# Will this change to a Trainium2 kernel pass its check?

The kernel runs 4 model parts in a row (lintf, samvit, mingru, tinystar) on the 8 cores of one Trainium2 chip. It is written with Tile and Bass and kept as a source tree under src/, which a build step joins into one file. The check builds it, runs it in the instruction-level simulator with the race detector on, and compares the outputs with a reference. The source before the change passes.

## The change

~~~diff
--- a/src/lintf/mlp.py
+++ b/src/lintf/mlp.py
@@ -27,7 +27,7 @@
     p.act.engine.preload_act_table(FN.Gelu_apprx_tanh)
     spin(p, 4, 6)
     h2 = norm(p, x1)
-    p.stream.through("s.own", after=h2[0])
+    p.stream.through("s.wv", after=h2[0])
     hid = up_gelu(p, t("l.hid"), t("l.h2T"), t("l.up"), t("l.cols"), C.BIAS_UP, (0, 1, 2, 3), h2, [p.stream.mark("l.up0", "l.up1", "l.up2", "l.up3")] * 4)
     steps = [(t("l.hid")[:, j, :], t("l.down")[:, j, :], hid[j], p.stream.mark(f"l.down{j // 8}")) for j in range(16)]
     m = chain(p, bank.ap, [bias_row(p, t("l.rows"), C.ROW_DOWN, ALL, 128)] + steps, bank.free, part="next")
--- a/src/samvit/attend.py
+++ b/src/samvit/attend.py
@@ -47,7 +47,7 @@
     v = chain(p, vb.ap[:, 0:384], rows_by(t("s.hT"), t("s.wv"), slice(0, 384)) + [bias_row(p, t("s.rows"), C.ROW_V, slice(0, 384), 128)])
     v = p.dve.after(v).tensor_copy(t("s.v"), vb.ap[:, 0:384].rearrange("p (h f) -> p h f", h=6))
     vb.free = v
-    p.stream.through("t.kn", after=q)
+    p.stream.through("s.up2", after=hT[0])
     return [q, k], v
 def stage(p, side):
     return project(p, norm(p, side))
--- a/src/samvit/mlp.py
+++ b/src/samvit/mlp.py
@@ -44,7 +44,7 @@
     x1 = projected(p, heads)
     spin(p, 4, 6)
     h2, xh = norm(p, x1)
-    p.stream.through("m.wo", after=h2[0])
+    p.stream.through("t.kn", after=h2[0])
     hid = up_gelu(p, t("s.hid"), t("s.h2T"), t("s.up"), t("s.cols"), C.BIAS_UP, (0, 1, 6, 7), h2, [p.stream.mark("s.up0", "s.up1", "s.up2")] * 3)
     for c, out in enumerate(halves(p, PARTIAL)):
         steps = [bias_row(p, t("s.half"), C.ROW_DOWN, C.COLS[c], 128)]
--- a/src/schedule.py
+++ b/src/schedule.py
@@ -29,7 +29,7 @@
     m_own, m_late = m_loads.batches(p)
     vec, kn, vn, t_first, t_late = t_loads.batches(p, core)
     p.stream.add_first(first[:2] + m_own[:1] + [vec])
-    for batches in (first[2:], [kn], second, m_own[1:], m_late, t_first, [vn], t_late):
+    for batches in (first[2:], second, m_own[1:], [kn], m_late, t_first, [vn], t_late):
         p.stream.add(batches)
 def run(tc, ins, outs):
     with ExitStack() as stack, tc.manual_schedule():
@@ -51,7 +51,7 @@
             y = l_mlp.stage(p, l_mix.stage(p, k, states))
             warm.spin(p, 0, 10)
             rows = exchange.swap(p, "rows", t("l.pair")[:, 0, :], t("l.pair")[:, 1, :], y)
-            p.stream.through("s.up2", after=rows.here)
+            p.stream.through("s.far", after=rows.here)
         with p.section("samvit"):
             s_attend.prepare(p)
             qk, v = s_attend.stage(p, side)
~~~

## Review

The change reorders the batches in src/schedule.py and moves four stream.through points. Which files and lines define the stream, its through, add and mark functions, and where are they called?

~~~text
$ grep -rnE 'stream|def through|def mark|def add' src
src/tinystar/query.py:39:    p.stream.through("t.down", after=hT)
src/tinystar/query.py:76:        p.bank[bank].free = p.act.after(m, p.stream.mark("t.vn")).copy(dst, src)
src/tinystar/mlp.py:12:    m = turned_product(p, p.bank[1], t("t.wo"), [(k, t("t.mT")[:, k, :]) for k in range(6)], B, 6, [mT, p.stream.mark("t.wo")])
src/tinystar/mlp.py:29:    hid = up_gelu(p, t("t.hid"), x, t("t.up"), t("t.cols"), C.BIAS_UP, (0, 1, 2), h2s.there, [p.stream.mark("t.up")] * 3, per_bank=1)
src/tinystar/mlp.py:32:        steps = [(t("t.sel"), t("t.x1")[:, C.COLS[c]]), bias_row(p, t("t.eighth"), C.ROW_DOWN, C.COLS[c], C.TOTAL)] + [(t("t.hid")[:, j, :], t("t.down")[:, j, C.COLS[c]], hid[j], p.stream.mark("t.down")) for j in range(3)]
src/tinystar/loads.py:3:from src.common.stream import Batch
src/tinystar/attend.py:41:            lane = p.pe.after(m, p.stream.mark("t.vn"), v if j == 5 else None, p.bank[MIX].free)
src/samvit/mlp.py:23:        x1 = chain(p, out, [(other[:, k, :], t("s.far")[:, k, C.COLS[c]]) for k in range(3)], [heads.there, p.stream.mark("s.far")], part="next")
src/samvit/mlp.py:47:    p.stream.through("m.wo", after=h2[0])
src/samvit/mlp.py:48:    hid = up_gelu(p, t("s.hid"), t("s.h2T"), t("s.up"), t("s.cols"), C.BIAS_UP, (0, 1, 6, 7), h2, [p.stream.mark("s.up0", "s.up1", "s.up2")] * 3)
src/samvit/mlp.py:51:        steps += [(t("s.hid")[:, j, :], t("s.down")[:, j, C.COLS[c]], hid[j], p.stream.mark(f"s.down{j // 6}")) for j in range(12)]
src/samvit/loads.py:2:from src.common.stream import Batch
src/samvit/attend.py:50:    p.stream.through("t.kn", after=q)
src/schedule.py:31:    p.stream.add_first(first[:2] + m_own[:1] + [vec])
src/schedule.py:33:        p.stream.add(batches)
src/schedule.py:38:        p.stream.add(l_loads.batches(p))
src/schedule.py:42:            p.stream.through("l.up0")
src/schedule.py:45:            p.stream.through("t.vec")
src/schedule.py:50:            p.stream.through("l.down1", after=states.here)
src/schedule.py:54:            p.stream.through("s.up2", after=rows.here)
src/schedule.py:61:            p.stream.through("s.down1", after=heads.here)
src/schedule.py:65:            p.stream.through("m.gate", after=halves.here)
src/schedule.py:71:            p.stream.through("m.up", after=pieces.here)
src/schedule.py:75:            p.stream.through("m.down", after=trail.here)
src/schedule.py:82:            p.stream.through("t.vn")
src/schedule.py:89:            p.stream.hold(h2s.here)
src/common/stream.py:14:    def add(self, batches):
src/common/stream.py:16:    def add_first(self, batches):
src/common/stream.py:18:    def through(self, name, after=None):
src/common/stream.py:40:    def mark(self, *names):
src/common/thin.py:10:def add_rows(p, outs, src, mark):
src/common/program.py:4:from src.common.stream import Stream
src/common/program.py:20:        self.stream = Stream(self)
src/common/program.py:33:            self.stream.begin()
src/common/program.py:36:            self.stream.finish(done)
src/mingru/mlp.py:32:    p.stream.through("t.wv", after=h2)
src/mingru/mlp.py:38:                m = chain(p, p.bank[b].ap[:, n * rows : n * rows + rows], [(w[:, k, j * 128 : j * 128 + 128], t("m.h2T")[:, k, :]) for k in range(4)], [h2, p.stream.mark("m.gate", "m.up"), p.bank[b].free])
src/mingru/mlp.py:43:    steps = [(j, t("m.hid")[:, j, :], hid[j // 4], p.stream.mark("m.down")) for j in range(12)]
src/mingru/loads.py:1:from src.common.stream import Batch
src/mingru/scan.py:15:    mf, mu, my = chain(p, f, over(t("m.wf")), [pieces.there, p.stream.mark("m.wf", "m.wu", "m.wy"), [p.bank[b].free for b in (4, 5, 6)]]), chain(p, u, over(t("m.wu"))), chain(p, y, over(t("m.wy")))
(51 lines in all)
~~~

The definitions lie in src/common/stream.py at lines 14, 16, 18 and 40. What do through and mark do when a batch is already sent or not yet sent, and which queue and waits does a batch get?

~~~text
$ cat -n src/common/stream.py | sed -n '1,75p'
1	from src.common.lanes import Mark
2	RING = 24
3	class Batch:
4	    def __init__(self, name, loads, queue="sync"):
5	        self.name, self.loads, self.queue = name, loads, queue
6	class Stream:
7	    def __init__(self, program):
8	        self.nc = program.nc
9	        self.ring = [program.tc.alloc_semaphore(f"load{i}") for i in range(RING)]
10	        self.order, self.issued = [], 0
11	        self.begin()
12	    def begin(self):
13	        self.count, self.live, self.done = [0] * RING, {}, []
14	    def add(self, batches):
15	        self.order += batches
16	    def add_first(self, batches):
17	        self.order[:0] = batches
18	    def through(self, name, after=None):
19	        self.hold(after)
20	        while True:
21	            batch = self.order.pop(0)
22	            self.issue(batch)
23	            if batch.name == name:
24	                return
25	    def hold(self, mark):
26	        if mark is not None:
27	            self.nc.sync.wait_ge(mark.sem, mark.count)
28	    def issue(self, batch):
29	        slot = self.issued % RING
30	        self.issued += 1
31	        engine = getattr(self.nc, batch.queue)
32	        if self.count[slot]:
33	            engine.wait_ge(self.ring[slot], self.count[slot])
34	        for dst, src in batch.loads:
35	            engine.dma_start(out=dst, in_=src).then_inc(self.ring[slot], 16)
36	        self.count[slot] += 16 * len(batch.loads)
37	        mark = self.live[batch.name] = Mark(self.ring[slot], self.count[slot])
38	        self.done += [(mark, dst) for dst, _ in batch.loads]
39	        return mark
40	    def mark(self, *names):
41	        return [self.live.get(n) for n in names]
42	    def finish(self, done):
43	        for mark, ap in self.done:
44	            t = ap.tensor
45	            done.setdefault((mark.sem, mark.count), []).append(t[tuple(slice(None) for _ in t.shape)])
~~~

Through (lines 18-24) pops and issues batches until the named one, on an empty order pop fails, and mark (line 41) yields None for a batch not yet issued, so a wait can vanish without an error. In which order does src/schedule.py add batches and call through?

~~~text
$ cat -n src/schedule.py | sed -n '1,80p'
1	from contextlib import ExitStack
2	from src.common import consts, exchange, outputs, slots, warm
3	from src.common.program import Program
4	from src.lintf import attend as l_attend
5	from src.lintf import loads as l_loads
6	from src.lintf import mix as l_mix
7	from src.lintf import mlp as l_mlp
8	from src.lintf import plan as l_plan
9	from src.mingru import loads as m_loads
10	from src.mingru import mlp as m_mlp
11	from src.mingru import plan as m_plan
12	from src.mingru import scan as m_scan
13	from src.mingru import windows as m_windows
14	from src.samvit import attend as s_attend
15	from src.samvit import loads as s_loads
16	from src.samvit import mlp as s_mlp
17	from src.samvit import plan as s_plan
18	from src.samvit import scores as s_scores
19	from src.tinystar import attend as t_attend
20	from src.tinystar import keys as t_keys
21	from src.tinystar import loads as t_loads
22	from src.tinystar import mlp as t_mlp
23	from src.tinystar import plan as t_plan
24	from src.tinystar import query as t_query
25	from src.tinystar import total as t_total
26	PLAN = [*consts.PLAN, *slots.PLAN, *l_plan.PLAN, *s_plan.PLAN, *m_plan.PLAN, *t_plan.PLAN]
27	def fill(p, core):
28	    first, second = s_loads.batches(p, core)
29	    m_own, m_late = m_loads.batches(p)
30	    vec, kn, vn, t_first, t_late = t_loads.batches(p, core)
31	    p.stream.add_first(first[:2] + m_own[:1] + [vec])
32	    for batches in (first[2:], [kn], second, m_own[1:], m_late, t_first, [vn], t_late):
33	        p.stream.add(batches)
34	def run(tc, ins, outs):
35	    with ExitStack() as stack, tc.manual_schedule():
36	        p = Program(tc, ins, outs, PLAN, stack)
37	        t, nc = p.t, p.nc
38	        p.stream.add(l_loads.batches(p))
39	        side = nc.vector.snap(nc.vector.partition_id() // 4)
40	        p.gathered = slots.gathered(p)
41	        with p.section("lintf"):
42	            p.stream.through("l.up0")
43	            core = nc.sync.partition_id()
44	            fill(p, core)
45	            p.stream.through("t.vec")
46	            consts.make(p)
47	            nc.gpsimd.remote_dma_hostgen_rebase()
48	            k, mine = l_attend.stage(p)
49	            states = exchange.gather(p, "states", t("l.states"), t("l.mine").rearrange("p j f -> p (j f)"), mine)
50	            p.stream.through("l.down1", after=states.here)
51	            y = l_mlp.stage(p, l_mix.stage(p, k, states))
52	            warm.spin(p, 0, 10)
53	            rows = exchange.swap(p, "rows", t("l.pair")[:, 0, :], t("l.pair")[:, 1, :], y)
54	            p.stream.through("s.up2", after=rows.here)
55	        with p.section("samvit"):
56	            s_attend.prepare(p)
57	            qk, v = s_attend.stage(p, side)
58	            m_windows.prepare(p)
59	            mT = s_scores.stage(p, qk, v)
60	            heads = exchange.swap(p, "heads", t("s.other"), t("s.mT").rearrange("p j r -> p (j r)"), mT)
61	            p.stream.through("s.down1", after=heads.here)
62	            s_mlp.early(p, mT)
63	            part = s_mlp.stage(p, heads)
64	            halves = exchange.scatter(p, "halves", t("s.halves"), t("s.part"), part, "R (m S j) c -> S (R m j) c", m=4, j=4)
65	            p.stream.through("m.gate", after=halves.here)
66	        with p.section("mingru"):
67	            m_scan.prepare(p)
68	            t_keys.turn(p, range(0, 12), (4, 5, 6, 7), t_keys.double(p))
69	            piece, y1 = m_windows.stage(p, None)
70	            pieces = exchange.gather(p, "pieces", t("m.pieces"), t("m.piece").rearrange("p k r -> p (k r)"), piece)
71	            p.stream.through("m.up", after=pieces.here)
72	            warm.spin(p, 1, 18)
73	            g = m_scan.stage(p, pieces)
74	            trail = exchange.scatter(p, "trail", t("m.gT"), t("m.g"), g)
75	            p.stream.through("m.down", after=trail.here)
76	            m_mlp.early(p)
77	            warm.spin(p, 1, 12)
78	            m_mlp.stage(p, trail)
79	            exchange.to_first(p, "outs", [(p.gathered["y0"], t("l.pair")[:, 1, :]), (p.gathered["y1"], t("m.y1"))], y1)
80	        with p.section("tinystar"):
~~~

The file src/common/stream.py also shows a ring of 24 semaphores, a batch waiting on its engine for the slot's previous count only where that count is not 0 (lines 32-33). Which batches, destinations and queues does src/samvit/loads.py define, and in which order are they returned?

~~~text
$ cat -n src/samvit/loads.py | sed -n '1,60p'
1	from concourse import bass
2	from src.common.stream import Batch
3	from src.common.vectors import tall_loads, tiled, wide_loads
4	from src.samvit import config as C
5	def batches(p, core):
6	    i, t = (lambda n: p.ins["samvit_" + n]), p.t
7	    w = lambda name, src: Batch("s." + name, list(zip((t("s." + name)[:, 0:4, :], t("s." + name)[:, 4:6, :]), tiled(i(src), joined=True))))
8	    half = core // 4
9	    halves = i("w_o").rearrange("(a k p) n -> a p k n", a=2, p=128)
10	    pick = lambda a: halves[bass.ds(a, 1), :, :, :].rearrange("a p k n -> (a p) k n")
11	    up, down = tiled(i("w_up")), i("w_down").rearrange("(k p) n -> p k n", p=128)
12	    first = [
13	        Batch("s.vec", wide_loads([i(n) for n in C.WIDE], t("s.wide")) + tall_loads([i(n) for n in C.TALL], t("s.tall"))),
14	        Batch("s.rows", wide_loads([i(n) for n in C.ROWS], t("s.rows"))),
15	        Batch("s.hank", [(t("s.hank"), bass.AP(i("pos_bias").tensor, 384, [[1, 128], [1023, 6], [1, 128]]))]),
16	        w("wq", "w_q"),
17	        w("wk", "w_k"),
18	        w("wv", "w_v"),
19	        Batch("s.own", [(t("s.own"), pick(half))]),
20	        Batch("s.far", [(t("s.far"), pick(1 - half))]),
21	        *[Batch(f"s.up{c}", [(t("s.up")[:, 2 * c : 2 * c + 2, :], up[:, 2 * c : 2 * c + 2, :])]) for c in range(3)],
22	    ]
23	    return first, [
24	        *[Batch(f"s.down{c}", [(t("s.down")[:, 6 * c : 6 * c + 6, :], down[:, 6 * c : 6 * c + 6, :])]) for c in range(2)],
25	    ]
~~~

With the change, s.own and s.far come after rows.here, s.up0 to s.up2 after hT[0], and t.kn leaves after the whole of m_own[1:] instead of before s.down0. The change moves through to hT[0] in project and leaves the other waits of src/samvit/attend.py as they are. What are hT, q and k there, which marks do the readers wait on, and is hT[0] a mark?

~~~text
$ cat -n src/samvit/attend.py | sed -n '1,60p'
1	from concourse import bass
2	from src.common.isa import ALU, FN
3	from src.common.mm import bias_row, chain, cols_by, rows_by
4	from src.common.norm import centred, statistics
5	from src.common.turn import bf16, scaled, turn
6	from src.common.vectors import JOINED, REPEATED, SIX, columns
7	from src.common.warm import spin
8	from src.samvit import config as C
9	EVEN, ODD = 5, 6
10	Q_BANKS, K_BANKS = (2, 3, 7), (0, 1, 2)
11	def prepare(p):
12	    t = p.t
13	    p.act.engine.preload_act_table(FN.Exp)
14	    parts = [(t("s.wide"), JOINED), (t("s.wide"), SIX), (t("s.tall"), [slice(0, 128)])]
15	    p.cols_s = columns(p, t("s.cols"), parts, 7, None, p.act)
16	    p.dve.tensor_scalar(t("s.half")[:2, :], t("s.rows")[:2, :], 0.5, None, ALU.mult)
17	    for par, b in enumerate((EVEN, ODD)):
18	        chain(p, p.bank[b].ap[:, 0:384], [(t("flip"), t("s.hank")[:, par::2, :])], part="first")
19	def norm(p, side):
20	    t, cols = p.t, p.t("s.cols")
21	    x = t("s.x").rearrange("p a f -> p (a f)")
22	    m = p.dve.tensor_copy(t("s.x"), t("l.pair")[:, bass.ds(side, 1), :])
23	    spin(p, 4, 2, m)
24	    root = statistics(p, x, C.CHUNKS, t("stat"), t("mean"), t("root")[:, 0:1], C.EPS, m)
25	    xn = centred(p, t("s.xn")[:, 0:512], x, t("mean"), t("root")[:, 0:1], root)
26	    turned = turn(p, t("s.xn")[:, 0:512], (0, 1), (REPEATED[0:3], REPEATED[3:6]), xn)
27	    marks = []
28	    for lane, bank in ((p.dve, 0), (p.act, 1)):
29	        for n in range(3):
30	            i = 3 * bank + n
31	            m = scaled(p, lane, t("s.hT")[:, i, :], bf16(p.bank[bank])[:, n * 128 : n * 128 + 128],
32	                       C.column(cols, C.TILES_A, i, C.GAIN_A), C.column(cols, C.TILES_A, i, C.BIAS_A), [turned[bank], p.cols_s])
33	        p.bank[bank].free = m
34	        marks.append(m)
35	    return marks
36	def project(p, hT):
37	    t, cols = p.t, p.t("s.cols")
38	    vb = p.bank[4]
39	    for j in range(3):
40	        s = slice(j * 128, j * 128 + 128)
41	        qb, kb = p.bank[Q_BANKS[j]], p.bank[K_BANKS[j]]
42	        q = chain(p, qb.ap[:, 0:128], cols_by(t("s.hT"), t("s.wq"), s), [hT, qb.free])
43	        q = p.dve.after(q).tensor_scalar(t("s.qT")[:, j, :], qb.ap[:, 0:128], cols[:, C.BIAS_Q + j : C.BIAS_Q + j + 1], C.SCALE, ALU.add, ALU.mult)
44	        k = chain(p, kb.ap[:, 0:128], cols_by(t("s.hT"), t("s.wk"), s), kb.free)
45	        k = p.act.after(k).activation(t("s.kT")[:, j, :], kb.ap[:, 0:128], FN.Identity, bias=cols[:, C.BIAS_K + j : C.BIAS_K + j + 1])
46	        qb.free, kb.free = q, k
47	    v = chain(p, vb.ap[:, 0:384], rows_by(t("s.hT"), t("s.wv"), slice(0, 384)) + [bias_row(p, t("s.rows"), C.ROW_V, slice(0, 384), 128)])
48	    v = p.dve.after(v).tensor_copy(t("s.v"), vb.ap[:, 0:384].rearrange("p (h f) -> p h f", h=6))
49	    vb.free = v
50	    p.stream.through("t.kn", after=q)
51	    return [q, k], v
52	def stage(p, side):
53	    return project(p, norm(p, side))
~~~

hT is a list of two marks, of bank 0 and bank 1. The list of callers showed that src/samvit/mlp.py line 48 takes the marks of s.up0 to s.up2 and line 23 that of s.far. Which tiles does this file read, with which waits, before and after the moved through?

~~~text
$ cat -n src/samvit/mlp.py | sed -n '1,65p'
1	from src.common.gelu import up_gelu
2	from src.common.isa import ALU, FN
3	from src.common.mm import bias_row, chain
4	from src.common.norm import centred_halves, statistics
5	from src.common.turn import bf16, scaled, turn
6	from src.common.vectors import SIX
7	from src.common.warm import spin
8	from src.samvit import config as C
9	RESIDUAL, PARTIAL = 1, 2
10	def halves(p, pair):
11	    return [p.pairs[pair][:, 0, :], p.pairs[pair][:, 1, 0:256]]
12	def early(p, mT):
13	    t, x = p.t, p.t("s.x").rearrange("p a f -> p (a f)")
14	    for c, out in enumerate(halves(p, RESIDUAL)):
15	        cols = C.COLS[c]
16	        steps = [(t("ident"), x[:, C.CHUNKS[c]]), bias_row(p, t("s.rows"), C.ROW_O, cols, 128)]
17	        steps += [(t("s.mT")[:, k, :], t("s.own")[:, k, cols], mT) for k in range(3)]
18	        chain(p, out, steps, [p.bank[2].free, p.bank[3].free], part="first")
19	def projected(p, heads):
20	    t = p.t
21	    other = t("s.other").rearrange("p (k r) -> p k r", k=3)
22	    for c, out in enumerate(halves(p, RESIDUAL)):
23	        x1 = chain(p, out, [(other[:, k, :], t("s.far")[:, k, C.COLS[c]]) for k in range(3)], [heads.there, p.stream.mark("s.far")], part="next")
24	    return x1
25	def norm(p, x1):
26	    t, cols = p.t, p.t("s.cols")
27	    row = p.pairs[RESIDUAL][:, :, :].rearrange("p a f -> p (a f)")[:, 0:768]
28	    root = statistics(p, row, C.COLS, t("stat"), t("mean"), t("root")[:, 0:1], C.EPS, x1)
29	    xn = centred_halves(p, t("s.xn"), p.pairs[RESIDUAL][:, :, :], t("mean"), t("root")[:, 0:1], t("root")[:, 1:2], root)
30	    turned = turn(p, t("s.xn"), (0, 6), (SIX[0:3], SIX[3:6]), xn)
31	    marks = []
32	    for lane, bank, m0, first in ((p.dve, 0, turned[0], 0), (p.act, 6, turned[1], 3)):
33	        for n in range(3):
34	            k = first + n
35	            m = scaled(p, lane, t("s.h2T")[:, k, :], bf16(p.bank[bank])[:, n * 128 : n * 128 + 128],
36	                       C.column(cols, C.TILES_M, k, C.GAIN_M), C.column(cols, C.TILES_M, k, C.BIAS_M), m0)
37	        p.bank[bank].free = m
38	        marks.append(m)
39	    xh = p.act.after(xn).activation(t("s.xh"), row, FN.Copy, scale=0.5)
40	    return marks, xh
41	def stage(p, heads):
42	    t = p.t
43	    p.act.engine.preload_act_table(FN.Gelu_apprx_tanh)
44	    x1 = projected(p, heads)
45	    spin(p, 4, 6)
46	    h2, xh = norm(p, x1)
47	    p.stream.through("m.wo", after=h2[0])
48	    hid = up_gelu(p, t("s.hid"), t("s.h2T"), t("s.up"), t("s.cols"), C.BIAS_UP, (0, 1, 6, 7), h2, [p.stream.mark("s.up0", "s.up1", "s.up2")] * 3)
49	    for c, out in enumerate(halves(p, PARTIAL)):
50	        steps = [bias_row(p, t("s.half"), C.ROW_DOWN, C.COLS[c], 128)]
51	        steps += [(t("s.hid")[:, j, :], t("s.down")[:, j, C.COLS[c]], hid[j], p.stream.mark(f"s.down{j // 6}")) for j in range(12)]
52	        m = chain(p, out, steps, p.bank[4 + c].free)
53	        m = p.dve.after(m, xh).tensor_tensor(t("s.part")[:, C.COLS[c]], out, t("s.xh")[:, C.COLS[c]], ALU.add)
54	    return m
~~~

The key tile t.kn is loaded later now, and src/schedule.py line 68 calls t_keys.turn in the mingru section. Which wait does src/tinystar/keys.py put before its reads of t.kn?

~~~text
$ cat -n src/tinystar/keys.py | sed -n '1,60p'
1	from src.common.turn import bf16
2	def turn(p, seqs, banks, ready=None):
3	    t = p.t
4	    for n, b in enumerate(seqs):
5	        bank = p.bank[banks[n % len(banks)]]
6	        dst = bf16(bank)[:, 0:384]
7	        for i in range(3):
8	            lane = p.pe.after(ready, bank.free)
9	            src = t("t.kn")[:, b, 2 * i : 2 * i + 2, :].rearrange("p j e -> p (j e)")
10	            m = (lane if i == 2 else lane.quiet).transpose(dst[:, i * 128 : i * 128 + 128], src, t("ident"))
11	        out = t("t.kT")[:, b, :, :].rearrange("p i n -> p (i n)")
12	        bank.free = p.dve.after(m).tensor_copy(out, dst) if n % 2 else p.act.after(m).copy(out, dst)
13	def double(p):
14	    t = p.t
15	    return p.dve.tensor_copy(t("t.kn")[64:128, :, 5, :], t("t.kn")[0:64, :, 5, :])
~~~

Readers of s.wq, s.wk, s.wv and s.own in src/samvit and of t.kn in src/tinystar/keys.py take no load mark, so something wider must order them. What do section, begin and finish in src/common/program.py do at a section border?

~~~text
$ cat -n src/common/program.py | sed -n '1,80p'
1	from contextlib import contextmanager
2	from src.common.arena import Arena
3	from src.common.lanes import EPOCH, Lane
4	from src.common.stream import Stream
5	class Bank:
6	    def __init__(self, ap):
7	        self.ap, self.free = ap, None
8	class Program:
9	    def __init__(self, tc, ins, outs, plan, stack):
10	        self.tc, self.nc = tc, tc.nc
11	        nc = tc.nc
12	        self.ins = {k: v[tuple(slice(None) for _ in v.shape)] for k, v in ins.items()}
13	        self.outs = [v[:, :] for v in outs]
14	        engines = dict(pe=nc.tensor, act=nc.scalar, dve=nc.vector, pool=nc.gpsimd)
15	        self.lanes = {k: Lane(k, e, tc.alloc_semaphore("lane_" + k)) for k, e in engines.items()}
16	        self.pe, self.act, self.dve, self.pool = (self.lanes[k] for k in engines)
17	        self.arena = Arena(tc, plan, stack)
18	        self.pairs = self.arena.pairs
19	        self.bank = [Bank(self.pairs[i // 2][:, i % 2, :]) for i in range(8)]
20	        self.stream = Stream(self)
21	        self.entered = False
22	    def t(self, name):
23	        return self.arena.ap(name)
24	    @contextmanager
25	    def section(self, name):
26	        done = {}
27	        EPOCH[0] += 1
28	        with self.tc.tile_critical(name=name, done=done):
29	            for lane in self.lanes.values():
30	                lane.begin()
31	            for bank in self.bank:
32	                bank.free = None
33	            self.stream.begin()
34	            self.finished, self.foreign = {}, []
35	            yield
36	            self.stream.finish(done)
37	            for sem, count, ap in self.foreign:
38	                done.setdefault((sem, count), []).append(whole(ap))
39	            for lane in self.lanes.values():
40	                assert lane.covered, f"{name}: the last instructions of {lane.name} raise nothing"
41	                if lane.count:
42	                    late = [whole(a) for n, a in lane.touched.items() if n not in self.finished]
43	                    done.setdefault((lane.sem, lane.count), []).extend(late)
44	            for tensor, mark in self.finished.values():
45	                done.setdefault((mark.sem, mark.count), []).append(tensor)
46	    def finish(self, ap, mark):
47	        self.finished[ap.tensor.name] = (whole(ap), mark)
48	def whole(ap):
49	    t = ap.tensor
50	    return t[tuple(slice(None) for _ in t.shape)]
~~~

The batch order around t.kn depends on the batches of mingru. Which batches make up m_own and m_late in src/mingru/loads.py, and is m.wo the last of m_own?

~~~text
$ cat -n src/mingru/loads.py | sed -n '1,40p'
1	from src.common.stream import Batch
2	from src.common.vectors import tall_loads, tiled
3	from src.mingru import config as C
4	def batches(p):
5	    i, t = (lambda n: p.ins["mingru_" + n]), p.t
6	    plain = lambda name, src: Batch("m." + name, [(t("m." + name), i(src).rearrange("(k p) n -> p k n", p=128))])
7	    w = lambda name, src: Batch("m." + name, [(t("m." + name), tiled(i(src)))])
8	    row = lambda n: i(n).rearrange("(a n) -> a n", a=1)
9	    small = Batch("m.vec", tall_loads([i("b_u"), i("b_f")], t("m.vec")) + [
10	        (t("m.rows"), row("b_o")),
11	        (t("m.ga"), row("g_a").to_broadcast([C.OWN, C.WIDTH])),
12	        (t("m.gm"), row("g_m").to_broadcast([C.ROWS, C.WIDTH])),
13	    ])
14	    own = [small, w("wf", "w_f"), w("wu", "w_u"), w("wy", "w_y"), plain("wo", "w_o")]
15	    return own, [w("gate", "w_mgate"), w("up", "w_mup"), plain("down", "w_mdown")]
~~~

m.wo is the last of m_own (src/mingru/loads.py line 14), and samvit now issues s.up0 to s.up2 before their marks are taken. Open hazard: does up_gelu in src/common/gelu.py apply the load marks before its first read of s.up?

~~~text
$ cat -n src/common/gelu.py | sed -n '1,60p'
1	from src.common.isa import FN
2	PER_BANK = 4
3	def up_gelu(p, hid, xT, w, cols, bias, ring, ready, landed, per_bank=PER_BANK):
4	    tiles, rows, deep = hid.shape[1], hid.shape[2], xT.shape[1]
5	    marks = []
6	    for g in range(0, tiles, per_bank):
7	        bank = p.bank[ring[(g // per_bank) % len(ring)]]
8	        mine = range(g, min(g + per_bank, tiles))
9	        for j in mine:
10	            for k in range(deep):
11	                lane = p.pe.after(ready, landed[g // per_bank], bank.free)
12	                last = j == mine[-1] and k == deep - 1
13	                m = (lane if last else lane.quiet).matmul(bank.ap[:, (j - g) * rows : (j - g + 1) * rows], w[:, k, j * 128 : j * 128 + 128], xT[:, k, :], start=k == 0, stop=k == deep - 1)
14	        for j in mine:
15	            marks.append(p.act.after(m).activation(hid[:, j, :], bank.ap[:, (j - g) * rows : (j - g + 1) * rows], FN.Gelu_apprx_tanh, bias=cols[:, bias + j : bias + j + 1]))
16	        bank.free = marks[-1]
17	    return marks
~~~

In src/common/gelu.py line 11 puts the marks before each matmul on w, so s.up has its waits; t.kn's readers are keys.py lines 9 and 15. Program.section passes done into tile_critical, so cross-section order of s.far and t.kn and the ring semaphores' counts across sections rest on the Tile library. Which lines of docs describe tile_critical, its done argument and the semaphores allocated for it?

~~~text
$ grep -rnE 'tile_critical|done=|alloc_semaphore' docs
(library or docs, not printed)
~~~

The grep pointed to docs/trainium-docs/programming-models/02-tile.md lines 118-173: what does a section with done wait for at its entry?

~~~text
$ cat -n docs/trainium-docs/programming-models/02-tile.md | sed -n '116,176p'
(library or docs, not printed)
~~~

02-tile.md showed that, with done= and subject to the duties of the kernel that it numbers, Tile orders the accesses in the body behind prior accesses to the same tensors, orders later code that depends on a listed tile behind its value, and holds back an increment of a listed semaphore, unless another core makes it, until the section before has brought that semaphore to its full count. src/mingru/scan.py was seen at line 15 alone. Does the changed kernel pass the build, the race detector and the comparison?

## Verdict

1. The change sends s.own and s.far after rows.here, s.up0 to s.up2 after hT[0], and t.kn behind m.wo after h2[0].
2. Order: each new name lies ahead in Stream.order, and m.wo is the last of m_own (mingru/loads.py 14). From m.gate on the order is the old one.
3. s.up weighs most. Its loads were in lintf, so the marks in samvit/mlp.py 48 were None and Tile ordered the reads across sections. Now load and read share the body of samvit, and Tile adds no wait between instructions of one body. The marks exist by line 48, and gelu.py 11 waits on all three.
4. s.own and s.far are still issued in lintf, t.kn still in samvit. Stream.finish lists them in done, so Tile orders mlp.py 17 and 23 and keys.py 9 and 15, which take no live load mark.
5. Ring: a section with more than 24 batches waits in stream.py 33. Samvit now has 3 + 2 + 4 + 1 + 1 = 11, so it takes no slot twice; across sections Tile holds a load's increment of a ring semaphore, which done lists, until the section before has brought that semaphore to its full count.
6. Sync waits for hT[0], a DVE mark made without any moved load, then heads.here, h2[0] and halves.here, in program order; no cycle was seen.
7. Still open: the unread rest of mingru/scan.py, of likely little weight.

Forecast: passes.

## The check

~~~text
tile_stack_lintf_samvit_mingru_tinystar.py: 46 modules, 1532 lines
Relative error of output 0 in the simulator: 2.730e-03
Relative error of output 1 in the simulator: 4.127e-03
Relative error of output 2 in the simulator: 5.179e-03
Relative error of output 3 in the simulator: 6.166e-03
1 passed
~~~

## What the pass rests on

The check printed one pass, with relative errors from 2.730e-03 to 6.166e-03, so the kernel passes. The load and the reads of s.up now lie in one section. Do the marks of s.up0 to s.up2 at line 48 of src/samvit/mlp.py alone carry the order from the loads to the matmuls?

The marks of s.up0, s.up1 and s.up2 make the PE wait for the three load semaphores before the first matmul of up_gelu reads s.up. The change moved these loads into the samvit section, where Tile adds no wait between instructions of the body. Without the marks the PE waits for h2 and the free banks, neither of which depends on the arrival of s.up. The race detector should then report RaceCondition between the DMA writes of s.up and the matmul reads, likely even where the bytes land in time.

~~~diff
--- a/src/samvit/mlp.py
+++ b/src/samvit/mlp.py
@@ -45,7 +45,7 @@
     spin(p, 4, 6)
     h2, xh = norm(p, x1)
     p.stream.through("t.kn", after=h2[0])
-    hid = up_gelu(p, t("s.hid"), t("s.h2T"), t("s.up"), t("s.cols"), C.BIAS_UP, (0, 1, 6, 7), h2, [p.stream.mark("s.up0", "s.up1", "s.up2")] * 3)
+    hid = up_gelu(p, t("s.hid"), t("s.h2T"), t("s.up"), t("s.cols"), C.BIAS_UP, (0, 1, 6, 7), h2, [None] * 3)
     for c, out in enumerate(halves(p, PARTIAL)):
         steps = [bias_row(p, t("s.half"), C.ROW_DOWN, C.COLS[c], 128)]
         steps += [(t("s.hid")[:, j, :], t("s.down")[:, j, C.COLS[c]], hid[j], p.stream.mark(f"s.down{j // 6}")) for j in range(12)]
~~~

Data race: the build should pass, and the simulator's race detector should stop the run with a RaceCondition on s.up between a load queued by sync and a PE matmul of samvit's up_gelu.

~~~text
tile_stack_lintf_samvit_mingru_tinystar.py: 46 modules, 1532 lines
E   concourse.bass_interp.WorkerRaceCondition: Worker process crashed during simulation: 2 (exit code 1), 6 (exit code 1)
E   Worker 2 raised bass_rust.RaceCondition: Single-core race (core 1)
E   READ(timed_kernel/s.up_137) without proper synchronization with prior op WRITE(timed_kernel/s.up_137) that updates load23 to 16, but this READ only waited on load23 >= 0. The prior op is SDMA packets on HWDGE queue of SP (qSPDynamicHW) engines 0,1,2,3,4,5,6,7,8,9,10,11,12,13,14,15 (#47 on engine 0).
E   Prior Instruction I-1118 :  SP DMACopy wait:S[lane_dve]>=32 out=[dt.bfloat16@timed_kernel/s.up_137_set:[[9216, 128], [1, 3072]]] in=[dt.bfloat16@samvit_w_up_set:[[9216, 128], [1, 3072]]] queue=qSPDynamicHW mode=Copy oob_is_err=True cce_op=AluOpType.bypass single_packet=False ant_dge_precooked=True  update:S[load23]+=16 layer=timed_kernel
E   Current Instruction I-1668 :  PE Matmult wait:S[lane_act]>=48 out=[dt.float32@pair0_set:[[1024, 128], [1, 128]]] in=[dt.bfloat16@timed_kernel/s.h2T_1641_set:[[768, 128], [1, 128]], dt.bfloat16@timed_kernel/s.up_137_set:[[9216, 128], [1, 128]]] start_tensor_calc=True stop_tensor_calc=False tile_size=(128, 128) tile_position=(0, 0)  layer=timed_kernel
E   Prior WRITE AP: PhysicalAccessPattern(ap=[[9216, 128], [1, 3072]], offset=0, dtype=dt.bfloat16, dynamic_ap_info=None, memref='timed_kernel/s.up_137', memsetref='timed_kernel/s.up_137_set', shape_register=None, bass_ap=None)
E   Current READ AP: PhysicalAccessPattern(ap=[[9216, 128], [1, 128]], offset=0, dtype=dt.bfloat16, dynamic_ap_info=None, memref='timed_kernel/s.up_137', memsetref='timed_kernel/s.up_137_set', shape_register=None, bass_ap=None)
E   Shadow view of prior WRITE:499
E   Shadow view of current READ:624
E   Prior Instruction Traceback:
E     File "test_sim_stack_lintf_samvit_mingru_tinystar.py", line 1161, in test_tile_stack_lintf_samvit_mingru_tinystar
E       _rtest()
E     File "test_sim_stack_lintf_samvit_mingru_tinystar.py", line 867, in test_tile_stack_lintf_samvit_mingru_tinystar
E       _ret = tile_stack_lintf_samvit_mingru_tinystar_kernel(tc, ins, outs)
E     File "src/main.py:16, in tile_stack_lintf_samvit_mingru_tinystar_kernel
E       schedule__run(tc, ins, outs)
E     File "src/schedule.py:57, in schedule__run
E       qk, v = samvit_attend__stage(p, side)
E     File "src/samvit/attend.py:53, in samvit_attend__stage
E       return samvit_attend__project(p, samvit_attend__norm(p, side))
E     File "src/samvit/attend.py:50, in samvit_attend__project
E       p.stream.through("s.up2", after=hT[0])
E     File "src/common/stream.py:22, in through
E       self.issue(batch)
E     File "src/common/stream.py:35, in issue
E       engine.dma_start(out=dst, in_=src).then_inc(self.ring[slot], 16)
E   Current Instruction Traceback:
E     File "test_sim_stack_lintf_samvit_mingru_tinystar.py", line 1161, in test_tile_stack_lintf_samvit_mingru_tinystar
E       _rtest()
E     File "test_sim_stack_lintf_samvit_mingru_tinystar.py", line 867, in test_tile_stack_lintf_samvit_mingru_tinystar
E       _ret = tile_stack_lintf_samvit_mingru_tinystar_kernel(tc, ins, outs)
E     File "src/main.py:16, in tile_stack_lintf_samvit_mingru_tinystar_kernel
E       schedule__run(tc, ins, outs)
E     File "src/schedule.py:63, in schedule__run
E       part = samvit_mlp__stage(p, heads)
E     File "src/samvit/mlp.py:48, in samvit_mlp__stage
E       hid = common_gelu__up_gelu(p, t("s.hid"), t("s.h2T"), t("s.up"), t("s.cols"), samvit_config__BIAS_UP, (0, 1, 6, 7), h2, [None] * 3)
E     File "src/common/gelu.py:13, in common_gelu__up_gelu
E       m = (lane if last else lane.quiet).matmul(bank.ap[:, (j - g) * rows : (j - g + 1) * rows], w[:, k, j * 128 : j * 128 + 128], xT[:, k, :], start=k == 0, stop=k == deep - 1)
E     File "src/common/lanes.py:9, in <lambda>
...
E     File "src/common/lanes.py:30, in issue
E       inst = getattr(self.engine, op)(*args, **how)
E   caused by RuntimeError: in instruction I-1668: OpDebugInfo(OpDebugInfoData { op_name: None, tensorizer_id: None, filename: Some("tile_stack_lintf_samvit_mingru_tinystar.py"), lineno: Some(94), bass_funcname: Some("common_lanes__Lane.issue"), kernel_name: Some("test_tile_stack_lintf_samvit_mingru_tinystar:timed_kernel"), 
E   (The other workers' errors are in this exception's `raised`, and on stderr.)
1 failed
~~~

## Why

The change moves the loads of s.up from the lintf section into the samvit section, where the matmuls of up_gelu read that tile. Line 48 of src/samvit/mlp.py takes their three marks after src/samvit/attend.py line 50 has issued the loads, and src/common/gelu.py line 11 makes the PE wait on them. The changed kernel passed; with the marks replaced by None, a PE matmul read s.up having waited only for load23 >= 0, while the load raises load23 to 16: RaceCondition. The runs isolate neither the single marks nor the moves of s.own, s.far and t.kn. In these versions, s.up loaded in the section of its reads held with the marks and failed without them, while s.up loaded in the earlier lintf section held although its marks were None.

Read before the verdict: src/common/stream.py:1-75, src/schedule.py:1-80, src/samvit/loads.py:1-60, src/samvit/attend.py:1-60, src/samvit/mlp.py:1-65, src/tinystar/keys.py:1-60, src/common/program.py:1-80, src/mingru/loads.py:1-40, src/common/gelu.py:1-60, docs/trainium-docs/programming-models/02-tile.md:116-176.
